# Will this change to a Trainium2 kernel pass its check?

The kernel runs 3 model parts in a row (gpt2xl, stablelm, starcoder3) on the 8 cores of one Trainium2 chip. It is written with Tile and Bass and kept as a source tree under src/, which a build step joins into one file. The check builds it, runs it in the instruction-level simulator with the race detector on, and compares the outputs with a reference. The source before the change passes.

## The change

~~~diff
--- a/src/common/exchange.py
+++ b/src/common/exchange.py
@@ -7,14 +7,14 @@
     def slot(self):
         self.used += 1
         return self.cc.sems[self.used - 1]
-    def gather(self, out, src, pattern, **sizes):
+    def gather(self, pattern, *sends, **sizes):
+        self._send("repeat", pattern, sends, sizes)
+    def scatter(self, pattern, *sends, **sizes):
+        self._send("rearrange", pattern, sends, sizes)
+    def _send(self, kind, pattern, sends, sizes):
         sem = self.slot()
-        inc = self.cc.remote_dma_broadcast_einops(out, src, remote_sem=sem, repeat=pattern, sizes=sizes)
-        self.cc.wait_inc(sem, inc, acquire=[out])
-    def scatter(self, out, src, pattern, **sizes):
-        sem = self.slot()
-        inc = self.cc.remote_dma_broadcast_einops(out, src, remote_sem=sem, rearrange=pattern, sizes=sizes)
-        self.cc.wait_inc(sem, inc, acquire=[out])
+        inc = sum(self.cc.remote_dma_broadcast_einops(out, src, remote_sem=sem, sizes=sizes, **{kind: pattern}) for out, src in sends)
+        self.cc.wait_inc(sem, inc, acquire=[out for out, _ in sends])
     def to_rank0(self, out, src):
         cc, sem, m = self.cc, self.slot(), self.m
         peers = [get_cc_xor_peer_info(rank, rank) for rank in range(1, 8)]
--- a/src/common/tables.py
+++ b/src/common/tables.py
@@ -16,5 +16,6 @@
     m.silu_free, m.silu_ready, m.todo = [(), ()], [None, None], Backlog()
     m.y0all = m.nc.dram_tensor("y0all", [8, 32, 1600], BF16)[:, :, :]
     m.y0rest = m.nc.dram_tensor("y0rest", [512, 1600], BF16)[:, :]
+    m.y2 = m.nc.dram_tensor("y2", [24, 3072], BF16)[:, :]
     m.y1a, m.y1b = (m.nc.dram_tensor(f"y1{n}", [rows, 2048], BF16)[:, :] for n, rows in (("a", 64), ("b", 128)))
 
--- a/src/gpt2xl/exchanges.py
+++ b/src/gpt2xl/exchanges.py
@@ -3,12 +3,12 @@
     for blocks in ((0, 2), (2, 3)) if not half else ((0, 3),):
         lo = 16 * c.place(3 * half + blocks[0])
         hi = lo + 16 * (blocks[1] - blocks[0])
-        x.scatter(m.mixown[lo:hi, :, :], m.mix[half][:, blocks[0]:blocks[1], :], "R (S a) i f -> S (i a) R f")
+        x.scatter("R (S a) i f -> S (i a) R f", (m.mixown[lo:hi, :, :], m.mix[half][:, blocks[0]:blocks[1], :]))
 def gather_h2(m, x):
     for dst, src in zip(m.h2T, (m.h2own[:, 1, 0:c.CUT], m.h2own[:, 1, c.CUT:], m.h2own[:, 0])):
-        x.gather(dst.rearrange("p r k t -> p r (k t)"), src.rearrange("p k t -> p (k t)"), "R p f -> S p R f")
+        x.gather("R p f -> S p R f", (dst.rearrange("p r k t -> p r (k t)"), src.rearrange("p k t -> p (k t)")))
 def scatter_part(m, x, b):
-    x.scatter(m.recv[b], m.part[b % 2], "R (S a) n -> S (R a) n")
+    x.scatter("R (S a) n -> S (R a) n", (m.recv[b], m.part[b % 2]))
 def send_y0(m, x):
     x.to_rank0(m.y0all, m.y0[64:96, :])
 def store_y0(m):
@@ -16,7 +16,7 @@
         m.nc.sync.dma_start(m.outs[0][128 * b:128 * b + 128, :].rearrange("(r a) n -> r a n", r=8), m.y0all[:, 16 * b:16 * b + 16, :],
                             cond=m.pid == 0, max_dma_last_dim=1600)
 def gather_rest(m, x):
-    x.gather(m.y0rest, m.y0[0:64, :], "R (i a) n -> S (i R a) n", i=4)
+    x.gather("R (i a) n -> S (i R a) n", (m.y0rest, m.y0[0:64, :]), i=4)
 def store_rest(m):
     m.nc.sync.dma_start(m.outs[0][256:768, :], m.y0rest, cond=m.pid == 0, max_dma_last_dim=1600)
 
--- a/src/gpt2xl/head24.py
+++ b/src/gpt2xl/head24.py
@@ -29,8 +29,8 @@
     flip.copied(m, s, m.act, m.kT24, ps[:, 96:192], mark, bank)
     flip.copied(m, s, m.act, m.qT24[0:64, :], ps[:, 0:96], mark, bank)
 def gather(m, x):
-    x.gather(m.K24[0:64, :, :], m.kT24, "R p t -> S p R t")
-    x.gather(m.V24[:, :, 0:64], m.qkv24[:, 128:192], "R p e -> S p R e")
+    x.gather("R p t -> S p R t", (m.K24[0:64, :, :], m.kT24))
+    x.gather("R p e -> S p R e", (m.V24[:, :, 0:64], m.qkv24[:, 128:192]))
 def load_tables(m, s):
     own = np.array([128 * ((p + 2) % 6) + a for p in range(6) for a in range(16)], np.float32)
     core = 16 * np.arange(8, dtype=np.float32)
--- a/src/schedule.py
+++ b/src/schedule.py
@@ -77,6 +77,7 @@
         mark = finish.run(m, s, (0, 1), low, c2.STATS, enter2.statistics(m, s))
         centred = enter2.centre(m, s, mark)
         down2.residual(m, s, centred[0])
+        down2.select(m, s, m.hidA, slice(0, 64))
         up.run(m, s, 0, high, [(f,) for f in range(4, 7)])
         enter2.turn(m, s, centred, low[0])
     enter2.gather(m, x)
@@ -85,8 +86,7 @@
     low, high = m.bank[0:4], m.bank[4:8]
     block(m, x, 5, high, lambda s: project3.load(m, s))
     with section(m, "ahead") as s:
-        zeros = down2.select(m, s, m.hidA, slice(0, 64))
-        ready = (*ahead2.hidden(m, s, m.bank[0:3]), zeros)
+        ready = ahead2.hidden(m, s, m.bank[0:3])
         first = ahead2.down(m, s, 0, (m.bank[3], m.bank[4]), ready)
         second = ahead2.down(m, s, 1, (m.bank[5], m.bank[6]), ready)
         first(s)
@@ -94,7 +94,7 @@
     with section(m, "ahead_b") as s:
         second(s)
     enter3.gather_parts(m, x, 1)
-    block(m, x, 2, low, lambda s: enter3.selectors(m, s))
+    block(m, x, 2, low, lambda s: (enter3.selectors(m, s), down2.select(m, s, m.hid2, slice(64, 192))))
     m.todo.add(hidden2.units(m, m.bank[5:8]))
 def starcoder3_enter(m, x):
     low, high = m.bank[0:4], m.bank[4:8]
@@ -128,7 +128,6 @@
         m.act.tick(m.nc.scalar.activation(m.warm, m.minus_half, mybir.ActivationFunctionType.Exp))
         s.last(m.act, m.warm, m.minus_half)
     with section(m, "values3") as s:
-        down2.select(m, s, m.hid2, slice(64, 192))
         mark = scores3.minus_max(m, s, views, marks, new_mark, new, past, m.bank[0])
         warm.keep(m, s, m.bank[5], 3)
         marks = scores3.exponentials(m, s, views, mark, new, past)
@@ -177,6 +176,6 @@
     phase(m, 3, m.h2T, gpt2xl_middle)
     gpt2xl_up(m)
     phase(m, 5, [*m.recv[0:2], m.h1T, m.y0all], gpt2xl_down)
-    phase(m, 15, [*m.recv[2:6], m.p16, m.p8, m.q72, m.kn, m.vn, m.mixall, m.recvA, m.y0rest], ahead, starcoder3_enter, starcoder3_attend)
-    phase(m, 5, [m.recvB, m.y1a, m.y1b, m.y2], starcoder3_leave)
+    phase(m, 15, [*m.recv[2:6], m.p16, m.p8, m.q72, m.kn, m.vn, m.mixall, m.recvA, m.recvB, m.y0rest, m.y1a, m.y1b, m.y2],
+          ahead, starcoder3_enter, starcoder3_attend, starcoder3_leave)
 
--- a/src/stablelm/ahead.py
+++ b/src/stablelm/ahead.py
@@ -31,7 +31,7 @@
     return marks
 def down(m, s, n, banks, ready):
     chains = [[(m.hidA[0:c.drows(f), f, :], m.wd2[0:c.drows(f), f, a:a + 512]) for f in range(c.FT)] for a in (1024 * n, 1024 * n + 512)]
-    outs, mark = gemm.beside(m, s, c.NA, 512, banks, chains, ready[0], later={3: ready[1], 5: ready[2]})
+    outs, mark = gemm.beside(m, s, c.NA, 512, banks, chains, ready[0], later={3: ready[1]})
     def follow(s):
         for g, line in enumerate((m.dve, m.act)):
             flip.copied(m, s, line, m.partA[n][:, 512 * g:512 * g + 512], outs[g], mark, banks[g])
--- a/src/stablelm/down.py
+++ b/src/stablelm/down.py
@@ -34,10 +34,9 @@
 def units(m, banks):
     return [partial(chunk, m, n, banks[n % len(banks)]) for n in range(4)]
 def scatter_a(m, x):
-    for n in range(2):
-        x.scatter(m.recvA[:, 1024 * n:1024 * n + 1024], m.partA[n], "R (S a) n -> S (R a) n")
+    x.scatter("R (S a) n -> S (R a) n", *((m.recvA[:, 1024 * n:1024 * n + 1024], m.partA[n]) for n in range(2)))
 def scatter_b(m, x, n):
-    x.scatter(m.recvB[:, 1024 * n:1024 * n + 1024], m.part2[n], "R (S a) n -> S (R a) n")
+    x.scatter("R (S a) n -> S (R a) n", (m.recvB[:, 1024 * n:1024 * n + 1024], m.part2[n]))
 def finish(m, s, bank):
     m.pe.wait(*bank.freed)
     for k, (lhsT, src) in enumerate(((m.pick8[0:64, 16:48], m.recvA), (rows_of(m, 8, 32), m.recvB))):
@@ -50,8 +49,7 @@
              for g in range(4)]
     bank.freed = tuple(marks)
 def send(m, x):
-    for dst, rows in ((m.y1a, slice(0, 8)), (m.y1b, slice(8, 24))):
-        x.gather(dst, m.y1[rows, :], "R a n -> S (R a) n")
+    x.gather("R a n -> S (R a) n", (m.y1a, m.y1[0:8, :]), (m.y1b, m.y1[8:24, :]))
 def store(m):
     for to, src in ((0, m.y1a), (64, m.y1b[64:128, :]), (128, m.y1b[0:64, :])):
         m.nc.sync.dma_start(m.outs[1][to:to + 64, :], src, cond=m.pid == 0, max_dma_last_dim=2048)
--- a/src/stablelm/enter.py
+++ b/src/stablelm/enter.py
@@ -36,5 +36,5 @@
     s.last(m.dve, m.gained, m.cols2, bank.f32)
 def gather(m, x):
     for j in range(2):
-        x.gather(m.h1T[:, 8 * j:8 * j + 8, :], m.h1own[j].rearrange("p k a -> p (k a)"), "R p f -> S p R f")
+        x.gather("R p f -> S p R f", (m.h1T[:, 8 * j:8 * j + 8, :], m.h1own[j].rearrange("p k a -> p (k a)")))
 
--- a/src/stablelm/plan.py
+++ b/src/stablelm/plan.py
@@ -11,14 +11,14 @@
     m.gained = p("gained", "E", 12288, [128, 256], F32)
     m.h1own = [p(f"h1own{j}", "G", 13952 + 512 * j, [128, c.KT, 16]) for j in range(2)]
     m.h1T = p("h1T", "E", 0, [128, 16, 256])
-    m.siluA = p("siluA", "E", 8960, [128, c.FT, c.NA], F32)
-    m.hidA = p("hidA", "E", 8192, [128, c.FT, c.NA])
+    m.siluA = p("siluA", "G", 5376, [128, c.FT, c.NA], F32)
+    m.hidA = p("hidA", "F", 11136, [128, c.FT, c.NA])
     m.partA = [p(f"partA{n}", "F", 2048 * n, [64, c.D // 2]) for n in range(2)]
     m.recvA = p("recvA", "F", 12672, [64, c.D])
     m.hid2 = p("hid2", "G", 5376, [128, c.FT, c.NB])
     m.silu = [p(f"silu{i}", "G", 6912 + 512 * i, [128, c.NB], F32) for i in range(2)]
     m.part2 = [p(f"part2{n}", "B", 2048 * n, [128, 1024]) for n in range(2)]
-    m.recvB = p("recvB", "G", 0, [128, c.D])
+    m.recvB = p("recvB", "E", 8192, [128, c.D])
     m.y1 = p("y1own", "C", 0, [24, c.D])
     m.st2 = p("st2", "K", 1824, [96, 5, 6], F32)
     m.mv2 = p("mv2", "K", 2272, [96, 4], F32)
--- a/src/starcoder3/enter.py
+++ b/src/starcoder3/enter.py
@@ -4,8 +4,8 @@
 from src.starcoder3 import config as c
 ALU = mybir.AluOpType
 def gather_parts(m, x, n):
-    x.gather(m.p16[:, 1024 * n:1024 * n + 1024], m.partA[n][1:33:2, :], "R p n -> S (R p) n")
-    x.gather(m.p8[64 * n:64 * n + 64, :], m.partA[n][33:49:2, :], "R p n -> S (R p) n")
+    x.gather("R p n -> S (R p) n", (m.p16[:, 1024 * n:1024 * n + 1024], m.partA[n][1:33:2, :]),
+             (m.p8[64 * n:64 * n + 64, :], m.partA[n][33:49:2, :]))
 def selectors(m, s):
     for n, to in enumerate(m.spread):
         src = m.ident[:, 64 * n:64 * n + 64].rearrange("p (g t) -> p g t", g=2).unsqueeze(2).to_broadcast([128, 2, 4, 32])
--- a/src/starcoder3/output.py
+++ b/src/starcoder3/output.py
@@ -11,7 +11,7 @@
     (low, high), mark = gemm.twins(m, s, 24, 384, bank, pairs, *marks)
     gemm.summed(m, s, m.y3, low, high, m.y3low, mark, bank)
 def gather(m, x):
-    x.gather(m.y2, m.y3, "R t n -> S t R n")
+    x.gather("R t n -> S t (R n)", (m.y2, m.y3))
 def store(m):
-    m.nc.sync.dma_start(m.outs[2], m.y2.rearrange("t r n -> t (r n)"))
+    m.nc.sync.dma_start(m.outs[2], m.y2)
 
--- a/src/starcoder3/plan.py
+++ b/src/starcoder3/plan.py
@@ -7,7 +7,7 @@
     m.V3 = p("V3", "B", 3584, [128, c.PAIRS, c.NJ, 128])
     m.w3 = p("w3", "B", 0, [128, c.KT, 448])
     m.w3s = p("w3s", "E", 13312, [128, 2, c.KT, 32])
-    m.b3w = p("b3w", "E", 10496, [24, 448])
+    m.b3w = p("b3w", "E", 13312, [24, 448])
     m.p16 = p("p16", "D", 12800, [128, c.DIN])
     m.p8 = p("p8", "D", 16896, [128, c.DIN // 2])
     m.wo3 = p("wo3", "B", 21504, [128, c.KT, 384])
@@ -33,7 +33,6 @@
     m.kn = p("kn", "F", 17280, [3, 256], F32)
     m.vn = p("vn", "F", 18304, [3, 256], F32)
     m.mixall = p("mixall", "B", 41504, [128, 8, 72])
-    m.y2 = p("y2", "E", 8192, [24, 8, 384])
     m.turn = [p(f"turn{i}", "D", 13824 + 512 * i, [72, 128], F32) for i in range(2)]
     m.turn += [p(f"turn{i}", "D", 12800 + i * 1024, [3, 256], F32) for i in (2, 3)]
     m.qr = p("qr", "D", 16896, [72, 128])
--- a/src/starcoder3/project.py
+++ b/src/starcoder3/project.py
@@ -5,20 +5,21 @@
     ready = m.stream.load(s, m.w3s, [(m.w3s[:, i].rearrange("p (g j) n -> p g (j n)", j=4), w) for i, w in enumerate(short)])
     w_q = m.ins["starcoder3_w_q"].rearrange("(g p j) n -> p g j n", g=6, j=4)
     m.stream.load(s, m.w3, [(m.w3[:, 4 * g:4 * g + 4, 0:384], w_q[:, g]) for g in range(6)])
+    copied = key_value_weights(m, s, ready)
     wide = lambda name: m.ins["starcoder3_" + name][None, :].partition_broadcast(24)
-    m.stream.load(s, m.b3w, [(m.b3w[:, a:a + n], wide(name)) for a, name, n in ((0, "b_q", 384), (384, "b_k", 32), (416, "b_v", 32))])
-    key_value_weights(m, s, ready)
+    parts = [(m.b3w[:, a:a + n], wide(name)) for a, name, n in ((0, "b_q", 384), (384, "b_k", 32), (416, "b_v", 32))]
+    m.stream.load(s, m.b3w, parts, copied)
 def key_value_weights(m, s, ready):
     m.pool.wait(ready)
     for i in range(2):
-        m.pool.tick(m.nc.gpsimd.tensor_copy(m.w3[:, :, 384 + 32 * i:416 + 32 * i], m.w3s[:, i]))
+        mark = m.pool.tick(m.nc.gpsimd.tensor_copy(m.w3[:, :, 384 + 32 * i:416 + 32 * i], m.w3s[:, i]))
     s.last(m.pool, m.w3, m.w3s)
+    return mark
 def run(m, s, ready, bank):
     pairs = [(m.ident[0:24, 0:24], m.b3w)] + [(m.h3T[:, k, :], m.w3[:, k, :]) for k in range(c.KT)]
     (low, high), mark = gemm.twins(m, s, 24, 448, bank, pairs, ready[0], later={9: ready[1], 17: ready[2]})
     gemm.summed(m, s, m.q3, low, high, m.q3low, mark, bank)
 def scatter(m, x):
-    x.scatter(m.q72, m.q3[:, 0:384].rearrange("t (h e) -> t h e", h=3), "R (S t) h e -> S (R t h) e")
-    x.scatter(m.kn, m.q3[:, 384:416], "R (S t) n -> S t (R n)")
-    x.scatter(m.vn, m.q3[:, 416:448], "R (S t) n -> S t (R n)")
+    x.scatter("R (S t) h e -> S (R t h) e", (m.q72, m.q3[:, 0:384].rearrange("t (h e) -> t h e", h=3)))
+    x.scatter("R (S t) n -> S t (R n)", (m.kn, m.q3[:, 384:416]), (m.vn, m.q3[:, 416:448]))
 
--- a/src/starcoder3/values.py
+++ b/src/starcoder3/values.py
@@ -23,5 +23,5 @@
     s.last(m.pe, m.V3, m.vnb, mix.f32)
     s.last(m.dve, m.mixT3, m.rs, mix.f32)
 def gather(m, x):
-    x.gather(m.mixall, m.mixT3, "R p n -> S p R n")
+    x.gather("R p n -> S p R n", (m.mixall, m.mixT3))
 
~~~

## Review

The diff moves siluA, hidA, recvB and b3w to new offsets and drops tile y2. Which other tiles lie in regions E, F and G at those offsets, over all plan files?

~~~text
$ grep -rnE '"[EFG]", |def p\(|partial\(.*place|"E"|"G"|"F"' src
src/starcoder3/plan.py:6:    m.Kn = p("Kn", "E", 0, [128, c.PAIRS, c.NJ, 128])
src/starcoder3/plan.py:9:    m.w3s = p("w3s", "E", 13312, [128, 2, c.KT, 32])
src/starcoder3/plan.py:10:    m.b3w = p("b3w", "E", 10496, [24, 448])
src/starcoder3/plan.py:26:    m.spread = [p("spread0", "G", 13952, [128, 2, 128], F32), p("spread1", "D", 18944, [128, 2, 128], F32)]
src/starcoder3/plan.py:32:    m.q72 = p("q72", "F", 16768, [72, 128], F32)
src/starcoder3/plan.py:33:    m.kn = p("kn", "F", 17280, [3, 256], F32)
src/starcoder3/plan.py:34:    m.vn = p("vn", "F", 18304, [3, 256], F32)
src/starcoder3/plan.py:36:    m.y2 = p("y2", "E", 8192, [24, 8, 384])
src/starcoder3/plan.py:45:    m.P3 = p("P3", "G", 0, [128, c.NJ, c.NS])
src/starcoder3/plan.py:46:    m.pnew = p("pnew", "G", 1600, [3, 72])
src/starcoder3/plan.py:47:    m.mixT3 = p("mixT3", "G", 1760, [128, 72])
src/starcoder3/plan.py:48:    m.rs = p("rs", "G", 1920, [128, 72], F32)
src/starcoder3/plan.py:49:    m.snb = p("snb", "G", 2208, [3, 72])
src/starcoder3/plan.py:50:    m.diag = p("diag", "G", 2368, [72, 72])
src/starcoder3/plan.py:51:    m.neg72 = p("neg72", "G", 2528, [72, 1], F32)
src/gpt2xl/plan.py:9:    m.wqk = [p(f"wqk{i}", "E", 3328 * i, [128, c.KT, 128]) for i in range(3)]
src/gpt2xl/plan.py:10:    m.wv = p("wv", "E", 9984, [128, c.KT, 192])
src/gpt2xl/plan.py:11:    m.w24 = p("w24", "E", 14976, [128, c.KT, 192])
src/gpt2xl/plan.py:13:    m.xhat = [p(f"centred{i}", "F", 3072 + 3200 * i, [128, c.D]) for i in range(3)]
src/gpt2xl/plan.py:14:    m.PT = [p(f"PT{i}", "F", 7680 + 4608 * i, [128, 6, c.HALF]) for i in range(2)]
src/gpt2xl/plan.py:15:    m.mix = [p(f"mix{h}", "F", 16896 + 1536 * h, [128, 3, 192]) for h in range(2)]
src/gpt2xl/plan.py:16:    m.mixown = p("mixown", "F", 0, [96, 8, 192])
src/gpt2xl/plan.py:17:    m.mixT = p("mixT", "F", 4096, [128, c.KT, 96])
src/gpt2xl/plan.py:18:    m.xhat2 = p("xhat2", "F", 7680, [96, c.D])
src/gpt2xl/plan.py:19:    m.h2own = p("h2own", "F", 10880, [128, 2, c.KT, 48])
src/gpt2xl/plan.py:20:    m.part = [p(f"part{i}", "F", 4736 + 3200 * i, [128, c.D]) for i in range(2)]
src/gpt2xl/plan.py:21:    m.QT = [p(f"QT{h}", "G", 2304 * h, [128, c.SLOTS, c.HALF]) for h in range(2)]
src/gpt2xl/plan.py:22:    m.KTr = [p(f"KTr{h}", "G", 4608 + 2304 * h, [128, c.SLOTS, c.HALF]) for h in range(2)]
src/gpt2xl/plan.py:23:    m.V = p("V", "G", 9216, [128, c.BLOCKS, c.SLOTS, 65])
src/gpt2xl/plan.py:24:    m.hid = [p(f"hid{h}", "G", 5376 * h, [128, 6, c.HALF]) for h in range(2)]
src/gpt2xl/plan.py:25:    m.hid6 = [p(f"hid6{h}", "G", 5376 * h + 4608, [128, c.HALF]) for h in range(2)]
src/gpt2xl/plan.py:26:    m.y0 = p("y0own", "G", 10752, [96, c.D])
src/gpt2xl/plan.py:32:    m.wup6 = p("wup6", "F", 13408, [128, c.KT, 128])
src/gpt2xl/plan.py:33:    m.rowd = p("rowd", "G", 10752, [96, c.D])
src/stablelm/plan.py:9:    m.sel = p("sel", "G", 14976, [96, c.NA + c.NB])
src/stablelm/plan.py:10:    m.xhatl = p("xhatl", "E", 8192, [96, c.D])
src/stablelm/plan.py:11:    m.gained = p("gained", "E", 12288, [128, 256], F32)
src/stablelm/plan.py:12:    m.h1own = [p(f"h1own{j}", "G", 13952 + 512 * j, [128, c.KT, 16]) for j in range(2)]
src/stablelm/plan.py:13:    m.h1T = p("h1T", "E", 0, [128, 16, 256])
src/stablelm/plan.py:14:    m.siluA = p("siluA", "E", 8960, [128, c.FT, c.NA], F32)
(46 lines in all)
~~~

The list gave E, F and G tiles, cut at 40 of 46 lines: Kn also starts at E 0 and wqk, wv, xhatl and y2 lie in E. Does Kn, at starcoder3/plan.py line 6, reach the new recvB at E 8192, and what else shares these regions there?

~~~text
$ cat -n src/starcoder3/plan.py | sed -n '1,55p'
1	from src.common.arena import BF16, F32
2	from src.starcoder3 import config as c
3	def place(m):
4	    p = m.arena.place
5	    m.KT3 = p("KT3", "A", 24576, [128, c.PAIRS, c.NJ, 128])
6	    m.Kn = p("Kn", "E", 0, [128, c.PAIRS, c.NJ, 128])
7	    m.V3 = p("V3", "B", 3584, [128, c.PAIRS, c.NJ, 128])
8	    m.w3 = p("w3", "B", 0, [128, c.KT, 448])
9	    m.w3s = p("w3s", "E", 13312, [128, 2, c.KT, 32])
10	    m.b3w = p("b3w", "E", 10496, [24, 448])
11	    m.p16 = p("p16", "D", 12800, [128, c.DIN])
12	    m.p8 = p("p8", "D", 16896, [128, c.DIN // 2])
13	    m.wo3 = p("wo3", "B", 21504, [128, c.KT, 384])
14	    m.gb3 = p("gb3", "K", 1408, [128, 12, 4])
15	    m.stage3 = p("stage3", "H", 1024, [12, 512])
16	    m.pick8 = p("pick8", "K", 3808, [128, 48])
17	    enter(m, p)
18	    attention(m, p)
19	def enter(m, p):
20	    m.x3w = m.nc.dram_tensor("x3w", [c.T, c.D], BF16)[:, :]
21	    m.arena.whole[m.x3w.tensor.name] = m.x3w
22	    m.x3 = p("x3", "D", 12800, [128, 512])
23	    m.xhat3 = p("xhat3", "D", 13824, [128, 512])
24	    m.gained3 = p("gained3", "D", 14848, [128, c.KT, 24], F32)
25	    m.h3T = p("h3T", "D", 17152, [128, c.KT, 24])
26	    m.spread = [p("spread0", "G", 13952, [128, 2, 128], F32), p("spread1", "D", 18944, [128, 2, 128], F32)]
27	    m.st3 = p("st3", "K", 1952, [128, 6], F32)
28	    m.mv3 = p("mv3", "K", 2272, [128, 4], F32)
29	    m.q3 = p("q3", "B", 0, [24, 448], F32)
30	    m.q3low = p("q3low", "B", 1792, [24, 448], F32)
31	def attention(m, p):
32	    m.q72 = p("q72", "F", 16768, [72, 128], F32)
33	    m.kn = p("kn", "F", 17280, [3, 256], F32)
34	    m.vn = p("vn", "F", 18304, [3, 256], F32)
35	    m.mixall = p("mixall", "B", 41504, [128, 8, 72])
36	    m.y2 = p("y2", "E", 8192, [24, 8, 384])
37	    m.turn = [p(f"turn{i}", "D", 13824 + 512 * i, [72, 128], F32) for i in range(2)]
38	    m.turn += [p(f"turn{i}", "D", 12800 + i * 1024, [3, 256], F32) for i in (2, 3)]
39	    m.qr = p("qr", "D", 16896, [72, 128])
40	    m.kr = p("kr", "D", 17152, [3, 256])
41	    m.vnb = p("vnb", "D", 17664, [3, 256])
42	    m.kT3 = p("kT3", "D", 18176, [128, 2, 3])
43	    m.qT3 = p("qT3", "D", 18208, [128, 72])
44	    m.mx3 = [p(f"mx3{i}", "D", 18368 + 160 * i, [128, 72]) for i in range(3)]
45	    m.P3 = p("P3", "G", 0, [128, c.NJ, c.NS])
46	    m.pnew = p("pnew", "G", 1600, [3, 72])
47	    m.mixT3 = p("mixT3", "G", 1760, [128, 72])
48	    m.rs = p("rs", "G", 1920, [128, 72], F32)
49	    m.snb = p("snb", "G", 2208, [3, 72])
50	    m.diag = p("diag", "G", 2368, [72, 72])
51	    m.neg72 = p("neg72", "G", 2528, [72, 1], F32)
52	    m.y3low = p("y3low", "H", 3712, [24, 384], F32)
53	    m.y3 = p("y3", "C", 4096, [24, 384])
54	    m.x3own = p("x3own", "C", 4864, [24, 384])
55	    m.bo3w = p("bo3w", "C", 5632, [24, 384])
~~~

The diff joins two phases in src/schedule.py and moves recvB, y1a, y1b, y2 into the start of phase 15. In what order do the sections from gpt2xl_down on run?

~~~text
$ cat -n src/schedule.py | sed -n '60,139p'
60	        weights(m, s, [(m.wd2, "stablelm_w_down")], mark)
61	        hidden2.up_weights(m, s)
62	        down2.load_selectors(m, s)
63	    with section(m, "up1") as s:
64	        up.run(m, s, 1, m.bank[0:4], ((0, 1, 2, 3), (4, 5, 6)), loads_of_the_next)
65	def block(m, x, b, banks, before=None):
66	    with section(m, f"down{b}") as s:
67	        if before:
68	            before(s)
69	        down.run(m, s, b, banks)
70	    exchanges.scatter_part(m, x, b)
71	def gpt2xl_down(m, x):
72	    low, high = m.bank[0:4], m.bank[4:8]
73	    block(m, x, 0, high)
74	    block(m, x, 1, low)
75	    with section(m, "up0") as s:
76	        up.run(m, s, 0, high, [(f,) for f in range(4)])
77	        mark = finish.run(m, s, (0, 1), low, c2.STATS, enter2.statistics(m, s))
78	        centred = enter2.centre(m, s, mark)
79	        down2.residual(m, s, centred[0])
80	        up.run(m, s, 0, high, [(f,) for f in range(4, 7)])
81	        enter2.turn(m, s, centred, low[0])
82	    enter2.gather(m, x)
83	    exchanges.send_y0(m, x)
84	def ahead(m, x):
85	    low, high = m.bank[0:4], m.bank[4:8]
86	    block(m, x, 5, high, lambda s: project3.load(m, s))
87	    with section(m, "ahead") as s:
88	        zeros = down2.select(m, s, m.hidA, slice(0, 64))
89	        ready = (*ahead2.hidden(m, s, m.bank[0:3]), zeros)
90	        first = ahead2.down(m, s, 0, (m.bank[3], m.bank[4]), ready)
91	        second = ahead2.down(m, s, 1, (m.bank[5], m.bank[6]), ready)
92	        first(s)
93	    enter3.gather_parts(m, x, 0)
94	    with section(m, "ahead_b") as s:
95	        second(s)
96	    enter3.gather_parts(m, x, 1)
97	    block(m, x, 2, low, lambda s: enter3.selectors(m, s))
98	    m.todo.add(hidden2.units(m, m.bank[5:8]))
99	def starcoder3_enter(m, x):
100	    low, high = m.bank[0:4], m.bank[4:8]
101	    with section(m, "rows3") as s:
102	        mark = enter3.sums(m, s, m.bank[4])
103	        m.todo.fill(s)
104	        mark = enter3.spread(m, s, mark, m.bank[0])
105	        m.todo.fill(s)
106	        mark = enter3.centre(m, s, mark, m.bank[0])
107	        h3 = enter3.turn(m, s, mark, m.bank[1])
108	        m.todo.fill(s)
109	        project3.run(m, s, h3, m.bank[2])
110	        m.todo.flush(s)
111	    project3.scatter(m, x)
112	    down2.scatter_a(m, x)
113	    block(m, x, 3, high)
114	    block(m, x, 4, low)
115	def starcoder3_attend(m, x):
116	    past, new = m.bank[1:3], m.bank[3]
117	    with section(m, "scores3") as s:
118	        turned = rotary3.key(m, s)
119	        q = rotary3.query(m, s, m.bank[0])
120	        keys3.load(m, s, m.V3, "v_past", q)
121	        weights(m, s, [(m.wo3, "starcoder3_w_o")])
122	        m.todo.fill(s)
123	        views, marks = scores3.past_scores(m, s, q, past)
124	        m.todo.fill(s)
125	        new_mark = scores3.new_scores(m, s, rotary3.key_columns(m, s, m.bank[4], turned), new)
126	        m.todo.fill(s)
127	        m.todo.flush(s)
128	        m.act.tick(m.nc.scalar.activation(m.warm, m.minus_half, mybir.ActivationFunctionType.Exp))
129	        s.last(m.act, m.warm, m.minus_half)
130	    with section(m, "values3") as s:
131	        down2.select(m, s, m.hid2, slice(64, 192))
132	        mark = scores3.minus_max(m, s, views, marks, new_mark, new, past, m.bank[0])
133	        warm.keep(m, s, m.bank[5], 3)
134	        marks = scores3.exponentials(m, s, views, mark, new, past)
135	        warm.keep(m, s, m.bank[5], 2)
136	        values3.run(m, s, marks, m.bank[4], m.bank[0])
137	    values3.gather(m, x)
138	    with section(m, "finish_b") as s:
139	        m.todo.fill(s, 2)
~~~

Kn's length depends on constants not yet seen; phase 15 runs blocks 5, 2, 3, 4. Open: overlap of recvB and Kn; siluA at G 5376 over hid[1]; moved selects. Where are these tiles read and written, and what are PAIRS and NJ?

~~~text
$ grep -rnE 'm\.(hid|hid6|hidA|siluA|hid2|recvB|Kn|b3w|xhatl|h2own|y2)\b|^ *(PAIRS|NJ|FT|NA|NB|HALF)\b.*=' src
src/starcoder3/config.py:4:PAIRS, NJ = 6, 11
src/starcoder3/output.py:14:    x.gather(m.y2, m.y3, "R t n -> S t R n")
src/starcoder3/output.py:16:    m.nc.sync.dma_start(m.outs[2], m.y2.rearrange("t r n -> t (r n)"))
src/starcoder3/project.py:9:    m.stream.load(s, m.b3w, [(m.b3w[:, a:a + n], wide(name)) for a, name, n in ((0, "b_q", 384), (384, "b_k", 32), (416, "b_v", 32))])
src/starcoder3/project.py:17:    pairs = [(m.ident[0:24, 0:24], m.b3w)] + [(m.h3T[:, k, :], m.w3[:, k, :]) for k in range(c.KT)]
src/starcoder3/plan.py:6:    m.Kn = p("Kn", "E", 0, [128, c.PAIRS, c.NJ, 128])
src/starcoder3/plan.py:10:    m.b3w = p("b3w", "E", 10496, [24, 448])
src/starcoder3/plan.py:36:    m.y2 = p("y2", "E", 8192, [24, 8, 384])
src/starcoder3/keys.py:8:    flat, out = (t.rearrange("p a j e -> p (a j) e") for t in (m.Kn, m.KT3))
src/starcoder3/keys.py:15:        s.last(m.pe, bank.f32, m.Kn, m.ident)
src/schedule.py:49:        keys3.load(m, s, m.Kn, "k_past", m.pe.mark())
src/schedule.py:88:        zeros = down2.select(m, s, m.hidA, slice(0, 64))
src/schedule.py:131:        down2.select(m, s, m.hid2, slice(64, 192))
src/schedule.py:181:    phase(m, 5, [m.recvB, m.y1a, m.y1b, m.y2], starcoder3_leave)
src/gpt2xl/down.py:4:    nc, at, hid, hid6 = m.nc, 128 * (c.place(b) % 3), m.hid[c.place(b) // 3], m.hid6[c.place(b) // 3]
src/gpt2xl/config.py:7:FT = 7
src/gpt2xl/norm2.py:14:    pad = m.pool.tick(m.nc.gpsimd.memset(m.h2own[64:128, :, 12, :], 0.0))
src/gpt2xl/norm2.py:15:    s.last(m.pool, m.h2own)
src/gpt2xl/norm2.py:19:    flip.scaled(m, s, ps, lambda k: m.h2own[0:c.krows(k), :, k, :], gains, biases, pad)
src/gpt2xl/exchanges.py:8:    for dst, src in zip(m.h2T, (m.h2own[:, 1, 0:c.CUT], m.h2own[:, 1, c.CUT:], m.h2own[:, 0])):
src/gpt2xl/plan.py:19:    m.h2own = p("h2own", "F", 10880, [128, 2, c.KT, 48])
src/gpt2xl/plan.py:24:    m.hid = [p(f"hid{h}", "G", 5376 * h, [128, 6, c.HALF]) for h in range(2)]
src/gpt2xl/plan.py:25:    m.hid6 = [p(f"hid6{h}", "G", 5376 * h + 4608, [128, c.HALF]) for h in range(2)]
src/gpt2xl/up.py:10:    hid = m.hid[half][:, f, :] if f < 6 else m.hid6[half]
src/stablelm/down.py:31:    pairs = [(m.hid2[0:c.drows(f), f, :], m.wd2[0:c.drows(f), f, a:a + 512]) for f in range(c.FT)]
src/stablelm/down.py:40:    x.scatter(m.recvB[:, 1024 * n:1024 * n + 1024], m.part2[n], "R (S a) n -> S (R a) n")
src/stablelm/down.py:43:    for k, (lhsT, src) in enumerate(((m.pick8[0:64, 16:48], m.recvA), (rows_of(m, 8, 32), m.recvB))):
src/stablelm/down.py:48:    s.last(m.pe, m.pick, m.pick8, m.recvA, m.recvB, bank.f32)
src/stablelm/config.py:2:NA, NB = 64, 128
src/stablelm/config.py:5:FT = 6
src/stablelm/plan.py:10:    m.xhatl = p("xhatl", "E", 8192, [96, c.D])
src/stablelm/plan.py:14:    m.siluA = p("siluA", "E", 8960, [128, c.FT, c.NA], F32)
src/stablelm/plan.py:15:    m.hidA = p("hidA", "E", 8192, [128, c.FT, c.NA])
src/stablelm/plan.py:18:    m.hid2 = p("hid2", "G", 5376, [128, c.FT, c.NB])
src/stablelm/plan.py:21:    m.recvB = p("recvB", "G", 0, [128, c.D])
src/stablelm/enter.py:14:    st, mv, out, y = m.st2[OWN, :, :], m.mv2[OWN, :], m.xhatl[OWN, :], m.y0[OWN, :]
src/stablelm/enter.py:23:        inst = nc.tensor.transpose(ps[:, 32 * k:32 * k + 32], m.xhatl[OWN, 128 * k:128 * k + 128], m.ident[OWN, OWN])
src/stablelm/enter.py:25:    s.last(m.pe, m.xhatl, m.ident, bank.f32)
src/stablelm/ahead.py:18:    act.activation(m.siluA[:, 0:5, :], gates[:, 0:5, :], ACT.Silu)
src/stablelm/ahead.py:19:    a = m.act.tick(act.activation(m.siluA[0:64, 5, :], gates[0:64, 5, :], ACT.Silu))
(47 lines in all)
~~~

Also open: hidA's selector rows lose their wait in ahead.py (ready[2] dropped from later in the diff). What does down at stablelm/ahead.py wait for now, and which engines write hidA and siluA in hidden?

~~~text
$ cat -n src/stablelm/ahead.py | sed -n '1,45p'
1	from concourse import mybir
2	from src.common import flip, gemm
3	from src.stablelm import config as c
4	ACT = mybir.ActivationFunctionType
5	ALU = mybir.AluOpType
6	def tiles(m, s, weights, bank, first=0):
7	    for f, w in enumerate(weights, first):
8	        for k in range(c.KT):
9	            inst = m.nc.tensor.matmul(bank.f32[:, c.NA * f:c.NA * f + c.NA], w[:, k, :], m.h1T[:, 0:4, 16 * k:16 * k + 16],
10	                                      start=k == 0, stop=k == c.KT - 1)
11	    return m.pe.tick(inst)
12	def hidden(m, s, banks):
13	    act, dve, cols = m.nc.scalar, m.nc.vector, [slice(128 * f, 128 * f + 128) for f in range(5)]
14	    gates, *ups = (bank.f32[:, 0:384].rearrange("p (f t) -> p f t", t=c.NA) for bank in banks)
15	    m.pe.wait(*banks[0].freed, *banks[1].freed, *banks[2].freed)
16	    ready = tiles(m, s, [m.wg[:, :, a] for a in cols] + [m.wgu], banks[0])
17	    m.act.wait(ready)
18	    act.activation(m.siluA[:, 0:5, :], gates[:, 0:5, :], ACT.Silu)
19	    a = m.act.tick(act.activation(m.siluA[0:64, 5, :], gates[0:64, 5, :], ACT.Silu))
20	    m.dve.wait(a, ready)
21	    dve.tensor_tensor(m.hidA[0:64, 5, :], m.siluA[0:64, 5, :], gates[64:128, 5, :], ALU.mult)
22	    marks = []
23	    for lo, hi, bank, up in ((0, 3, banks[1], ups[0]), (3, 5, banks[2], ups[1])):
24	        m.dve.wait(tiles(m, s, [m.wu[:, :, a] for a in cols[lo:hi]], bank, lo))
25	        marks.append(m.dve.tick(dve.tensor_tensor(m.hidA[:, lo:hi, :], m.siluA[:, lo:hi, :], up[:, lo:hi, :], ALU.mult)))
26	        bank.freed = (marks[-1],)
27	    banks[0].freed = (a, marks[0])
28	    s.last(m.pe, m.h1T, m.wg, m.wu, m.wgu, *(b.f32 for b in banks))
29	    s.last(m.act, m.siluA, banks[0].f32)
30	    s.last(m.dve, m.siluA, m.hidA, *(b.f32 for b in banks))
31	    return marks
32	def down(m, s, n, banks, ready):
33	    chains = [[(m.hidA[0:c.drows(f), f, :], m.wd2[0:c.drows(f), f, a:a + 512]) for f in range(c.FT)] for a in (1024 * n, 1024 * n + 512)]
34	    outs, mark = gemm.beside(m, s, c.NA, 512, banks, chains, ready[0], later={3: ready[1], 5: ready[2]})
35	    def follow(s):
36	        for g, line in enumerate((m.dve, m.act)):
37	            flip.copied(m, s, line, m.partA[n][:, 512 * g:512 * g + 512], outs[g], mark, banks[g])
38	    return follow
~~~

The selects for hidA and hid2 now run in other sections. What does select in stablelm/down.py write, on which engine, and with which waits and release marks, and what does chunk read?

~~~text
$ cat -n src/stablelm/down.py | sed -n '1,60p'
1	from functools import partial
2	import ml_dtypes
3	import numpy as np
4	from concourse import bass, mybir
5	from src.common import flip, gemm
6	from src.common.consts import rows_of
7	from src.stablelm import config as c
8	ALU = mybir.AluOpType
9	OWN = slice(64, 96)
10	def load_selectors(m, s):
11	    table = np.zeros((8, 32, c.NA + c.NB), np.float32)
12	    for r in range(8):
13	        for a in range(16):
14	            table[r, a, 16 * r + a if r < 4 else 64 + 16 * r + a] = 1
15	            if r < 4:
16	                table[r, 16 + a, 64 + 16 * r + a] = 1
17	    t = m.nc.inline_tensor(table.astype(ml_dtypes.bfloat16), "t_selectors")
18	    m.stream.load(s, m.sel, [(m.sel[OWN, :], t[bass.ds(m.pid, 1)].rearrange("r p n -> (r p) n"))])
19	def residual(m, s, ready):
20	    m.pool.wait(ready)
21	    m.pool.tick(m.nc.gpsimd.tensor_copy(m.wd2[OWN, 5, 0:c.DIN], m.y0[OWN, :]))
22	    m.pool.tick(m.nc.gpsimd.tensor_copy(m.wd2[OWN, 5, c.DIN:c.D], m.y0[OWN, 0:c.D - c.DIN]))
23	    s.last(m.pool, m.wd2, m.y0)
24	def select(m, s, hid, cols):
25	    mark = m.pool.tick(m.nc.gpsimd.tensor_copy(hid[OWN, 5, :], m.sel[OWN, cols]))
26	    s.last(m.pool, hid, m.sel)
27	    return mark
28	def chunk(m, n, bank, s):
29	    m.todo.flush(s)
30	    a, ps = 512 * n, bank.f32[:, 0:512]
31	    pairs = [(m.hid2[0:c.drows(f), f, :], m.wd2[0:c.drows(f), f, a:a + 512]) for f in range(c.FT)]
32	    mark = gemm.chain(m, s, ps, bank, pairs, later={4: m.silu_free[0], 5: m.silu_free[1]})
33	    return lambda s: flip.copied(m, s, (m.dve, m.act)[n % 2], m.part2[n // 2][:, a % 1024:a % 1024 + 512], ps, mark, bank)
34	def units(m, banks):
35	    return [partial(chunk, m, n, banks[n % len(banks)]) for n in range(4)]
36	def scatter_a(m, x):
37	    for n in range(2):
38	        x.scatter(m.recvA[:, 1024 * n:1024 * n + 1024], m.partA[n], "R (S a) n -> S (R a) n")
39	def scatter_b(m, x, n):
40	    x.scatter(m.recvB[:, 1024 * n:1024 * n + 1024], m.part2[n], "R (S a) n -> S (R a) n")
41	def finish(m, s, bank):
42	    m.pe.wait(*bank.freed)
43	    for k, (lhsT, src) in enumerate(((m.pick8[0:64, 16:48], m.recvA), (rows_of(m, 8, 32), m.recvB))):
44	        for g in range(4):
45	            inst = m.nc.tensor.matmul(bank.f32[32 * g:32 * g + 32, :], lhsT, src[:, 512 * g:512 * g + 512], start=not k, stop=k == 1,
46	                                      tile_position=(0, 32 * g))
47	    mark = m.pe.tick(inst)
48	    s.last(m.pe, m.pick, m.pick8, m.recvA, m.recvB, bank.f32)
49	    marks = [flip.copied(m, s, (m.dve, m.act)[g % 2], m.y1[:, 512 * g:512 * g + 512], bank.f32[32 * g:32 * g + 24, :], mark, bank)
50	             for g in range(4)]
51	    bank.freed = tuple(marks)
52	def send(m, x):
53	    for dst, rows in ((m.y1a, slice(0, 8)), (m.y1b, slice(8, 24))):
54	        x.gather(dst, m.y1[rows, :], "R a n -> S (R a) n")
55	def store(m):
56	    for to, src in ((0, m.y1a), (64, m.y1b[64:128, :]), (128, m.y1b[0:64, :])):
57	        m.nc.sync.dma_start(m.outs[1][to:to + 64, :], src, cond=m.pid == 0, max_dma_last_dim=2048)
~~~

Pool alone runs select, residual and h2own's memset shown so far; hidden has no wait on pool. hid[1] goes by c.place(b)//3. Where are section, phase, last, place(b), stream.load and the arena defined?

~~~text
$ grep -rnE 'def (section|phase|last|place|load|wait|tick|fill|flush|add|beside|chain|copied|__init__|__enter__|__exit__|take|free|krows|drows)\b|^class |def place|place = ' src
src/starcoder3/project.py:3:def load(m, s):
src/starcoder3/plan.py:3:def place(m):
src/starcoder3/keys.py:3:def load(m, s, dst, name, *after):
src/schedule.py:163:def phase(m, sems, outs, *stages):
src/common/flip.py:37:def copied(m, s, line, dst, ps, mark, bank, *free):
src/common/backlog.py:2:class Backlog:
src/common/backlog.py:3:    def __init__(self):
src/common/backlog.py:5:    def add(self, units):
src/common/backlog.py:7:    def fill(self, s, n=1):
src/common/backlog.py:12:    def flush(self, s):
src/common/arena.py:16:class Bank:
src/common/arena.py:17:    def __init__(self, nc, n):
src/common/arena.py:21:class Arena:
src/common/arena.py:22:    def __init__(self, nc):
src/common/arena.py:28:    def place(self, name, zone, at, shape, dtype=BF16):
src/common/gemm.py:2:def chain(m, s, out, bank, pairs, *ready, later=None):
src/common/gemm.py:28:def beside(m, s, rows, cols, banks, chains, *ready, later=None):
src/common/lines.py:2:class Line:
src/common/lines.py:3:    def __init__(self, m, name, engine, step=1):
src/common/lines.py:6:    def tick(self, inst):
src/common/lines.py:10:    def wait(self, *marks):
src/common/lines.py:20:class Section:
src/common/lines.py:21:    def __init__(self, m, serial):
src/common/lines.py:23:    def last(self, line, *tensors):
src/common/lines.py:27:    def fill(self, done):
src/common/lines.py:35:def section(m, name):
src/common/stream.py:3:class Stream:
src/common/stream.py:4:    def __init__(self, m):
src/common/stream.py:8:    def load(self, s, dst, parts, *after, reads=(), by=None):
src/common/tables.py:3:def place(m):
src/common/exchange.py:4:class Phase:
src/common/exchange.py:5:    def __init__(self, m, cc):
src/build.py:43:class Module:
src/build.py:44:    def __init__(self, name):
src/build.py:158:def load(name):
src/build.py:181:    def place(name):
src/gpt2xl/config.py:12:def place(b):
src/gpt2xl/config.py:14:def krows(k):
src/gpt2xl/plan.py:3:def place(m):
src/stablelm/config.py:11:def drows(f):
(42 lines in all)
~~~

Section lies in common/lines.py line 20 and phase in schedule.py line 163. Do section entry and Section.last make a later section's pool select on hidA wait, or the later PE reads in down wait for it?

~~~text
$ cat -n src/common/lines.py | sed -n '1,60p'
1	from contextlib import contextmanager
2	class Line:
3	    def __init__(self, m, name, engine, step=1):
4	        self.name, self.e, self.sem, self.step = name, engine, m.tc.alloc_semaphore("line_" + name), step
5	        self.n, self.seen, self.part = 0, {}, None
6	    def tick(self, inst):
7	        inst.then_inc(self.sem, self.step)
8	        self.n += self.step
9	        return self, self.n, self.part
10	    def wait(self, *marks):
11	        for mark in marks:
12	            if mark is None or mark[2] != self.part or self.seen.get(mark[0].name, 0) >= mark[1]:
13	                continue
14	            self.seen[mark[0].name] = mark[1]
15	            self.e.wait_ge(mark[0].sem, mark[1])
16	    def mark(self):
17	        return self, self.n, self.part
18	    def settle(self):
19	        self.wait(self.mark())
20	class Section:
21	    def __init__(self, m, serial):
22	        self.m, self.ends, self.serial = m, {}, serial
23	    def last(self, line, *tensors):
24	        for t in tensors:
25	            name = t.tensor.name
26	            self.ends.setdefault(name, [self.m.arena.whole[name], {}])[1][line.name] = (line, line.n)
27	    def fill(self, done):
28	        for t, by in self.ends.values():
29	            for line, n in by.values():
30	                done.setdefault((line.sem, n), []).append(t)
31	        for line in self.m.lines:
32	            if line.n:
33	                done.setdefault((line.sem, line.n), [])
34	@contextmanager
35	def section(m, name):
36	    done, s = {}, Section(m, m.sections)
37	    m.sections += 1
38	    for line in m.lines:
39	        line.n, line.seen, line.part = 0, {}, s.serial
40	    with m.tc.tile_critical(name=name, done=done):
41	        yield s
42	        s.fill(done)
43	def make(m):
44	    nc = m.nc
45	    m.sections = 0
46	    m.pe, m.act, m.dve, m.pool, m.sp = (
47	        Line(m, n, e) for n, e in (("pe", nc.tensor), ("act", nc.scalar), ("dve", nc.vector), ("pool", nc.gpsimd), ("sp", nc.sync)))
48	    m.lines = [m.pe, m.act, m.dve, m.pool, m.sp]
~~~

phase is defined at schedule.py line 163; the diff joins phases 15 and 5 at lines 180 and 181. What does phase open and assert, and where does the leave stage fill the backlog?

~~~text
$ cat -n src/schedule.py | sed -n '130,185p'
130	    with section(m, "values3") as s:
131	        down2.select(m, s, m.hid2, slice(64, 192))
132	        mark = scores3.minus_max(m, s, views, marks, new_mark, new, past, m.bank[0])
133	        warm.keep(m, s, m.bank[5], 3)
134	        marks = scores3.exponentials(m, s, views, mark, new, past)
135	        warm.keep(m, s, m.bank[5], 2)
136	        values3.run(m, s, marks, m.bank[4], m.bank[0])
137	    values3.gather(m, x)
138	    with section(m, "finish_b") as s:
139	        m.todo.fill(s, 2)
140	        finish.run(m, s, (2, 3, 4, 5), m.bank[0:4], c1.CHUNKS)
141	        m.todo.fill(s, 3)
142	    exchanges.gather_rest(m, x)
143	    exchanges.store_y0(m)
144	def starcoder3_leave(m, x):
145	    m.todo.add(down2.units(m, (m.bank[5], m.bank[6], m.bank[7])))
146	    for n in range(2):
147	        with section(m, f"down2_{n}") as s:
148	            if not n:
149	                enter3.own_columns(m, s)
150	                m.stream.load(s, m.bo3w, [(m.bo3w, m.ins["starcoder3_b_o"][None, :].partition_broadcast(24))])
151	            m.todo.fill(s, 2)
152	            m.todo.flush(s)
153	        down2.scatter_b(m, x, n)
154	    with section(m, "output3") as s:
155	        output3.run(m, s, m.bank[4])
156	    output3.gather(m, x)
157	    with section(m, "finish2") as s:
158	        down2.finish(m, s, m.bank[0])
159	    down2.send(m, x)
160	    exchanges.store_rest(m)
161	    output3.store(m)
162	    down2.store(m)
163	def phase(m, sems, outs, *stages):
164	    with exchange.opened(m, outs, sems) as cc:
165	        x = exchange.Phase(m, cc)
166	        for stage in stages:
167	            stage(m, x)
168	        assert x.used == sems, x.used
169	def run(m):
170	    prologue(m)
171	    front.run(m)
172	    with section(m, "vectors") as s:
173	        consts.turned(m, s, m.stage1c, m.cols1, 30, 33, m.bank[6])
174	        consts.turned(m, s, m.stage2, m.cols2, 0, 32, m.bank[7])
175	        constants3.gains(m, s, m.bank[5])
176	    phase(m, 5, [m.mixown, m.K24, m.V24], gpt2xl_attention)
177	    phase(m, 3, m.h2T, gpt2xl_middle)
178	    gpt2xl_up(m)
179	    phase(m, 5, [*m.recv[0:2], m.h1T, m.y0all], gpt2xl_down)
180	    phase(m, 15, [*m.recv[2:6], m.p16, m.p8, m.q72, m.kn, m.vn, m.mixall, m.recvA, m.y0rest], ahead, starcoder3_enter, starcoder3_attend)
181	    phase(m, 5, [m.recvB, m.y1a, m.y1b, m.y2], starcoder3_leave)
~~~

Stream.load is defined in common/stream.py line 8 and project3.load now gives it the pool mark copied for b3w over w3s at E 13312. On which queue does that load go, and does it wait for copied before it writes?

~~~text
$ cat -n src/common/stream.py | sed -n '1,50p'
1	from src.common.lines import Line
2	RING = 8
3	class Stream:
4	    def __init__(self, m):
5	        self.m, self.n = m, 0
6	        self.slots = [Line(m, f"load{i}", None, step=16) for i in range(RING)]
7	        m.lines += self.slots
8	    def load(self, s, dst, parts, *after, reads=(), by=None):
9	        slot, line = self.slots[self.n % RING], by or self.m.sp
10	        self.n += 1
11	        if slot.n:
12	            line.wait(slot.mark())
13	        line.wait(*after)
14	        for to, src in parts:
15	            mark = slot.tick(line.e.dma_start(to, src))
16	        s.last(slot, dst, *reads)
17	        return mark
18	def tiled(dst, src):
19	    n, rest = divmod(src.shape[0], 128)
20	    parts = [(dst[:, 0:n, :], src[0:n * 128, :].rearrange("(k p) n -> p k n", p=128))]
21	    return parts + ([(dst[0:rest, n, :], src[n * 128:, :])] if rest else [])
~~~

sp waits copied before b3w's load; section counts reset with tile_critical carrying done marks; phase asserts the slot count, and 15 fits: 4 blocks, 2, 2, 1, 1, 1, 2, 1, 1. Open: y2's undivided DRAM store and several views in one acquire. What do library lines say of max_dma_last_dim and acquire?

~~~text
$ grep -rnE 'max_dma_last_dim|def wait_inc|acquire\b.*(in|=|for) |already (exists|defined|allocated)|duplicate.*name|name.*(unique|duplicate)' lib/concourse
(library or docs, not printed)
~~~

quad_alltoall.py lines 1009 and 1122 give acquire a list of views built by a loop; no line gave a number for the default of max_dma_last_dim. Select of hid2 now precedes hidden2. Does hidden2 write hid2 rows 64 to 96 at f 5, and which half has place(b)?

~~~text
$ grep -rnE '\bhid2\b|m\.silu\[|silu_ready|% 6|whole\[|tc\.[a-z_]+\(|yield|outs = |ExternalOutput|swap|reserve|overlap|zones?\[' src
src/main.py:27:    with tc.manual_schedule():
src/starcoder3/plan.py:21:    m.arena.whole[m.x3w.tensor.name] = m.x3w
src/schedule.py:131:        down2.select(m, s, m.hid2, slice(64, 192))
src/common/arena.py:35:        self.whole[t.tensor.name] = t
src/common/gemm.py:29:    outs = [bank.f32[a:a + rows, 0:cols] for bank, a in zip(banks, (0, 64))]
src/common/lines.py:4:        self.name, self.e, self.sem, self.step = name, engine, m.tc.alloc_semaphore("line_" + name), step
src/common/lines.py:26:            self.ends.setdefault(name, [self.m.arena.whole[name], {}])[1][line.name] = (line, line.n)
src/common/lines.py:40:    with m.tc.tile_critical(name=name, done=done):
src/common/lines.py:41:        yield s
src/common/tables.py:16:    m.silu_free, m.silu_ready, m.todo = [(), ()], [None, None], Backlog()
src/common/exchange.py:32:    return m.tc.collective(replica_groups=CHIP, sems=sems, shared_outs=outs)
src/gpt2xl/config.py:13:    return (b - 2) % 6
src/gpt2xl/head24.py:35:    own = np.array([128 * ((p + 2) % 6) + a for p in range(6) for a in range(16)], np.float32)
src/stablelm/down.py:31:    pairs = [(m.hid2[0:c.drows(f), f, :], m.wd2[0:c.drows(f), f, a:a + 512]) for f in range(c.FT)]
src/stablelm/plan.py:18:    m.hid2 = p("hid2", "G", 5376, [128, c.FT, c.NB])
src/stablelm/hidden.py:19:    ps, tmp, r = bank.f32[:, 0:c.NB], m.silu[f % 2], c.frows(f)
src/stablelm/hidden.py:24:            m.silu_ready[f % 2] = m.act.tick(m.nc.scalar.activation(tmp[0:r, :], ps[0:r, :], ACT.Silu))
src/stablelm/hidden.py:25:            bank.freed = (m.silu_ready[f % 2],)
src/stablelm/hidden.py:28:            m.dve.wait(mark, m.silu_ready[f % 2])
src/stablelm/hidden.py:30:                inst = m.nc.vector.tensor_tensor(m.hid2[0:r, f, there], tmp[0:r, here], ps[128 - r:128, here], ALU.mult)
src/stablelm/hidden.py:33:            s.last(m.dve, bank.f32, tmp, m.hid2)
~~~

hidden.py line 30 writes hid2 rows 0 to r, and place(b) is (b - 2) % 6, so block 5 is position 3 (half 1) and blocks 2, 3, 4 are half 0. The value of frows(5), Tile's overlap tracking and the DMA default were not read. Does the changed kernel pass the check?

## Verdict

1. The change moves siluA, hidA, recvB and b3w, puts y2 in DRAM, hoists both selects, groups sends under one semaphore and joins two phases.
2. recvB, E 8192 to 12288 (2048 x 2 bytes), starts where h1T ends and stops where gained starts. xhatl is read in up0, before phase 15; w3s and b3w start at 13312. y2 and b3w leave their old ranges, and recvB now lies over part of them.
3. b3w lies over w3s in one section. Stream.load makes sp wait for copied, the mark of the second pool copy, and w3s's load was issued earlier: no cycle.
4. siluA, G 5376 to 6912, lies over the start of hid[1]. place(5) = 3 makes block 5 the last block to read that tile before ahead; blocks 2, 3, 4 use hid[0]. In hidden, ACT waits for the mark of PE's gate matmuls, which are traced after block 5's matmuls.
5. hidA, F 11136 to 11904, starts where part[1] ends; h2own belongs to an earlier phase.
6. ready[2] is gone, but select and residual record their pool marks with s.last in up0, a section before ahead. That Tile waits on these at entry is likely, not read.
7. hid2's select precedes hidden2, whose writes cover rows 0 to r; r is likely 64 at f 5, sparing rows 64 to 96.
8. Each grouped wait asks for the sum of its sends; slots come to 15.
9. Open, weighed as small: reuse of q3's bytes by part2 after its send, and y2's DRAM store at the default DMA limit.

Forecast: passes.

## The check

~~~text
tile_stack_gpt2xl_stablelm_starcoder3.py: 46 modules, 1823 lines
Relative error of output 0 in the simulator: 3.959e-03
Relative error of output 1 in the simulator: 5.808e-03
Relative error of output 2 in the simulator: 6.412e-03
1 passed
~~~

## What the pass rests on

The changed kernel passed, outputs within 7e-03 of the reference. b3w and w3s share bytes from E 13312 inside one section, and the only argument read between them is copied, given to stream.load. Does the check fail when that argument alone is taken away?

In project3.load, b3w (24 x 448 bf16, E 13312 to 14208) lies over w3s (E 13312 to 16384) in the same section. The mark copied makes sp wait for the second pool copy out of w3s before it starts the b3w loads. Without it, the b3w DMAs follow on sp with no order against the w3s load or the gpsimd copies: Stream.load's ring wait needs a slot already used in the section. Bias bytes may then land before the copies read w3s, so the race detector should report the overlap.

~~~diff
--- a/src/starcoder3/project.py
+++ b/src/starcoder3/project.py
@@ -8,7 +8,7 @@
     copied = key_value_weights(m, s, ready)
     wide = lambda name: m.ins["starcoder3_" + name][None, :].partition_broadcast(24)
     parts = [(m.b3w[:, a:a + n], wide(name)) for a, name, n in ((0, "b_q", 384), (384, "b_k", 32), (416, "b_v", 32))]
-    m.stream.load(s, m.b3w, parts, copied)
+    m.stream.load(s, m.b3w, parts)
 def key_value_weights(m, s, ready):
     m.pool.wait(ready)
     for i in range(2):
~~~

Likely a data race: the kernel should build, then the simulator should stop with RaceCondition on the bytes from E 13312, between a b3w load DMA and either the w3s load or the gpsimd copy that reads w3s.

~~~text
tile_stack_gpt2xl_stablelm_starcoder3.py: 46 modules, 1823 lines
E   concourse.bass_interp.WorkerRaceCondition: Worker process crashed during simulation: 1 (exit code 1), 2 (exit code 1), 3 (exit code 1), 4 (exit code 1), 5 (exit code 1), 6 (exit code 1), 7 (exit code 1), 8 (exit code 1)
E   Worker 1 raised bass_rust.RaceCondition: Single-core race (core 0)
E   WRITE(timed_kernel/b3w_221) without proper synchronization with prior op WRITE(timed_kernel/w3s_220) that updates line_load4 to 336, but this WRITE only waited on line_load4 >= 320. Both are SDMA packets (numbered per (queue, engine) ring, over the whole run, in the order their producers registered them): prior is packets on HWDGE queue of SP (qSPDynamicHW) engines 0,1,2,3,4,5,6,7,8,9,10,11,12,13,14,15 (#73 on engine 0); current is packets on HWDGE queue of SP (qSPDynamicHW) engines 0,1,2,3,4,5,6,7,8,9,10,11 (#81 on engine 0): the two DMAs spray these bytes over their engines differently (or the simulator does not know which engine moves which byte of one of them, as for a DMA transpose, or for engines the software DGE chose from a cursor the simulator does not know): some byte both touch may ride one engine in the earlier DMA and another in the later, so no ring position is credited. Remedy: wait the earlier DMA's semaphore before issuing the later one.
E   Prior Instruction I-2568 :  SP DMACopy wait:S[line_load4]>=320 out=[dt.bfloat16@timed_kernel/w3s_220_set:[[1536, 128], [128, 6], [1, 128]]] in=[dt.bfloat16@starcoder3_w_k_set:[[128, 128], [16384, 6], [1, 128]]] queue=qSPDynamicHW mode=Copy oob_is_err=True cce_op=AluOpType.bypass single_packet=False ant_dge_precooked=True  update:S[line_load4]+=16 layer=timed_kernel
E   Current Instruction I-2579 :  SP DMACopy out=[dt.bfloat16@timed_kernel/b3w_221_set:[[448, 24], [1, 384]]] in=[dt.bfloat16@starcoder3_b_q_set:[[0, 24], [1, 384]]] queue=qSPDynamicHW mode=Copy oob_is_err=True cce_op=AluOpType.bypass single_packet=False ant_dge_precooked=True  update:S[line_load6]+=16 layer=timed_kernel
E   Prior WRITE AP: PhysicalAccessPattern(ap=[[1536, 128], [128, 6], [1, 128]], offset=0, dtype=dt.bfloat16, dynamic_ap_info=None, memref='timed_kernel/w3s_220', memsetref='timed_kernel/w3s_220_set', shape_register=None, bass_ap=None)
E   Current WRITE AP: PhysicalAccessPattern(ap=[[448, 24], [1, 384]], offset=0, dtype=dt.bfloat16, dynamic_ap_info=None, memref='timed_kernel/b3w_221', memsetref='timed_kernel/b3w_221_set', shape_register=None, bass_ap=None)
E   Shadow view of prior WRITE:1450
E   Shadow view of current WRITE:1462
E   Prior Instruction Traceback:
E     File "test_sim_stack_gpt2xl_stablelm_starcoder3.py", line 1161, in test_tile_stack_gpt2xl_stablelm_starcoder3
E       _rtest()
E     File "test_sim_stack_gpt2xl_stablelm_starcoder3.py", line 867, in test_tile_stack_gpt2xl_stablelm_starcoder3
E       _ret = tile_stack_gpt2xl_stablelm_starcoder3_kernel(tc, ins, outs)
E     File "src/main.py:30, in tile_stack_gpt2xl_stablelm_starcoder3_kernel
E       schedule__run(m)
E     File "src/schedule.py:179, in schedule__run
E       schedule__phase(m, 15, [*m.recv[2:6], m.p16, m.p8, m.q72, m.kn, m.vn, m.mixall, m.recvA, m.recvB, m.y0rest, m.y1a, m.y1b, m.y2],
E     File "src/schedule.py:166, in schedule__phase
E       stage(m, x)
E     File "src/schedule.py:87, in schedule__ahead
E       schedule__block(m, x, 5, high, lambda s: starcoder3_project__load(m, s))
E     File "src/schedule.py:68, in schedule__block
E       before(s)
E     File "src/schedule.py:87, in <lambda>
E       schedule__block(m, x, 5, high, lambda s: starcoder3_project__load(m, s))
E     File "src/starcoder3/project.py:5, in starcoder3_project__load
E       ready = m.stream.load(s, m.w3s, [(m.w3s[:, i].rearrange("p (g j) n -> p g (j n)", j=4), w) for i, w in enumerate(short)])
E     File "src/common/stream.py:15, in load
E       mark = slot.tick(line.e.dma_start(to, src))
E   Current Instruction Traceback:
E     File "test_sim_stack_gpt2xl_stablelm_starcoder3.py", line 1161, in test_tile_stack_gpt2xl_stablelm_starcoder3
E       _rtest()
E     File "test_sim_stack_gpt2xl_stablelm_starcoder3.py", line 867, in test_tile_stack_gpt2xl_stablelm_starcoder3
E       _ret = tile_stack_gpt2xl_stablelm_starcoder3_kernel(tc, ins, outs)
E     File "src/main.py:30, in tile_stack_gpt2xl_stablelm_starcoder3_kernel
E       schedule__run(m)
E     File "src/schedule.py:179, in schedule__run
E       schedule__phase(m, 15, [*m.recv[2:6], m.p16, m.p8, m.q72, m.kn, m.vn, m.mixall, m.recvA, m.recvB, m.y0rest, m.y1a, m.y1b, m.y2],
E     File "src/schedule.py:166, in schedule__phase
...
E     File "src/common/stream.py:15, in load
E       mark = slot.tick(line.e.dma_start(to, src))
E   caused by RuntimeError: in instruction I-2579: OpDebugInfo(OpDebugInfoData { op_name: None, tensorizer_id: None, filename: Some("tile_stack_gpt2xl_stablelm_starcoder3.py"), lineno: Some(104), bass_funcname: Some("common_stream__Stream.load"), kernel_name: Some("test_tile_stack_gpt2xl_stablelm_starcoder3:timed_kernel"), 
E   (The other workers' errors are in this exception's `raised`, and on stderr.)
1 failed
~~~

## Why

In src/starcoder3/plan.py the change puts b3w at E 13312, where w3s also starts, and project3.load fills both in one section. In src/starcoder3/project.py gpsimd waits for ready, the mark of the w3s load, before copying out of w3s; sp then waits for copied, the mark of the second copy, before issuing b3w's DMAs. The changed kernel passed. With copied alone removed, worker 1 raised RaceCondition: b3w's write had waited for line_load4 only to 320, while the w3s write raises it to 336. That report pairs the two loads, not the gpsimd read. The runs do not isolate the other moves, the hoisted selects, the grouped sends or the joined phases. In these runs, b3w's load held on shared bytes behind copied, and failed on shared bytes without that wait.

Read before the verdict: src/starcoder3/plan.py:1-55, src/schedule.py:60-139, src/stablelm/ahead.py:1-45, src/stablelm/down.py:1-60, src/common/lines.py:1-60, src/schedule.py:130-185, src/common/stream.py:1-50.
